# Will this change to a Trainium2 kernel pass its check?

The kernel runs 3 model parts in a row (f5, fnetb, gmlpl) on the 8 cores of one Trainium2 chip. It is written with Tile and Bass and kept as a source tree under src/, which a build step joins into one file. The check builds it, runs it in the instruction-level simulator with the race detector on, and compares the outputs with a reference. The source before the change passes.

## The change

~~~diff
--- a/src/f5/attention.py
+++ b/src/f5/attention.py
@@ -9,8 +9,8 @@
 def cols(q):
     return slice(q, 256, 2)
 class Attention:
-    def __init__(self, env, q, k, v, values):
-        self.env, self.nc, self.q, self.k, self.v, self.values = env, env.nc, q, k, v, values
+    def __init__(self, env, q, k, v):
+        self.env, self.nc, self.q, self.k, self.v = env, env.nc, q, k, v
         self.neg, self.rec = env.sb("neg_m", [128, 12]), env.sb("rec", [128, 2, 2, 1], F32)
         self.p = [env.sb(f"p{h}", [128, 6, C.T]) for h in range(2)]
         self.out = {g: env.sb(f"mix{g}", [128, 2, 128]) for g in range(3)}
@@ -50,7 +50,7 @@
             self.free[f"e{b}"] = self.weighed[unit] = s.mark("act", exp)
     def product(self, s, unit):
         (h, g), ps = UNITS[unit], self.o_ps[:, 0:260].rearrange("p (q h e) -> p q h e", q=2, h=2)
-        s.need("pe", self.weighed[unit], self.valued, self.free.get("o"))
+        s.need("pe", self.weighed[unit], self.free.get("o"))
         for j in range(2):
             for i in range(6):
                 mm = self.nc.tensor.matmul(ps[:, j, h, :], self.p[h][:, i, 256 * g:256 * g + 256][:, cols(j)], self.v[:, i, h, :], start=i == 0, stop=i == 5)
@@ -78,21 +78,14 @@
         env = self.env
         self.e_ps = [env.ps(f"e_ps{i}", 4 + i, (128, 2, 256)) for i in range(2)]
         self.m_ps, self.o_ps = env.ps("m_ps", 6, (1, 2, 128)), env.ps("o_ps", 7)
-        tiles = [*(t for head in self.q for t in head), *self.k, self.v, self.neg, self.rec, *self.p, *self.e_ps, self.m_ps, self.o_ps,
-                 "ident", "zeros", *self.values.tiles()]
+        tiles = [*(t for head in self.q for t in head), *self.k, self.v, self.neg, self.rec, *self.p, *self.e_ps, self.m_ps, self.o_ps, "ident", "zeros"]
         with Section(self.env, "attention", tiles) as s:
-            self.values.second(s, self.e_ps[1][:].rearrange("p a b -> p (a b)"))
             self.append(s, 0)
-            self.free["e1"] = self.values.take_second(s)
             for j in range(2):
                 self.maximum(s, 1, j)
             for unit in range(7):
                 if unit < 6:
                     self.weights(s, unit, (0, 2))
-                if unit == 0:
-                    turned, take = self.values.turn(s, self.o_ps[:])
-                    s.need("act", turned)
-                    self.free["o"] = self.valued = s.mark("act", take())
                 if unit < 4:
                     self.maximum(s, unit + 2, 0)
                 if unit == LAST_LATE + 1:
--- a/src/f5/block.py
+++ b/src/f5/block.py
@@ -1,12 +1,7 @@
 from src.common import ffn, norms, packed
-from src.common.cores import own_rows
 from src.common.env import ALU, BF
 from src.common.warm import warm
 from src.f5 import config as C
-def load_rows(env, group):
-    x = env.sb(f"x_{group.name}", [128, group.W])
-    env.stream.load(x, own_rows(x, env.ins["f5_x"], group.first, group.n_sets, env.pid, group.G))
-    return x
 def turn_mix(env, group, g, got, mixT, bank):
     nc, ps = env.nc, env.ps(f"got_ps{g}_{group.name}", bank, (128, 2, 128), BF)
     for q in range(2):
--- a/src/f5/config.py
+++ b/src/f5/config.py
@@ -21,21 +21,20 @@
 WUP = Blocks("wup", 8, HID, 1, "f5_mod", "f5_early")
 WDOWN = Blocks("wdown", 16, D, 4, "f5_front", "f5_early")
 WEIGHTS = [WO, WUP, WDOWN]
-BUFFERS = {"mod_rows": ([32, 512], F32), "mod_rest": ([32, 2, 512], F32), **{f"got{g}": ([128, 2, 128], BF) for g in range(3)},
+BUFFERS = {"mod_rows": ([32, 512], F32), **{f"xT{g}": ([128, 8, 256], BF) for g in (1, 2, 0)}, "mod_rest": ([32, 2, 512], F32), **{f"got{g}": ([128, 2, 128], BF) for g in range(3)},
            **{f"y{g}_all": ([128, 2, 768], BF) for g in (2, 1)}}
 REST_BUFFERS = {"y_early_all": ([128, 2, 1024], BF), "y_late_end": ([128, 4, 256], BF)}
 PLAN = [
     ("condr", 256, "start", "f5_front"), ("cond_t", 512, "start", "f5_front"), ("cond_s", 512, "start", "f5_front"),
     ("cond_c", 32, "start", "f5_qkv"), ("bmod", 2048, "start", "f5_qkv"), ("mod_mine", 2048, "start", "f5_front"),
-    ("mod_mine_b", 4096, "f5_mod", "f5_qkv"), ("vT0", 768, "f5_qkv", "f5_att"), ("vT1", 768, "f5_qkv", "f5_att"), ("mod_rows", 2048, "start", "f5_qkv"), ("mod_rest", 4096, "start", "f5_ffn"),
+    ("mod_mine_b", 4096, "f5_mod", "f5_qkv"), *((f"vT{_g}", 512, "f5_qkv", "f5_att") for _g in range(3)), ("mod_rows", 2048, "start", "f5_qkv"), ("mod_rest", 4096, "start", "f5_ffn"),
     ("mod_c", 32, "f5_mod", "f5_qkv"), ("mod1", 32, "f5_mod", "f5_qkv"), ("mod0", 32, "f5_mod", "f5_qkv"),
-    ("x_st0", 96, "start", "f5_qkv"), ("x_st1", 96, "start", "f5_qkv"), ("x_mv0", 32, "start", "f5_qkv"), ("x_mv1", 32, "start", "f5_qkv"),
-    ("xhat0", 2048, "x0", "f5_qkv"), ("xhat1", 2048, "x0", "f5_qkv"), ("xT0", 6144, "x0", "f5_att"), ("xT1", 6144, "x0", "f5_att"),
+    ("x_st", 96, "start", "f5_mod"), ("x_mv", 32, "start", "f5_mod"), ("x_own", 2048, "start", "f5_mod"), ("xhat", 2048, "start", "f5_mod"),
+    ("xT_own", 1536, "start", "f5_qkv"), *((f"xT{_g}", 4096, "start", "f5_qkv") for _g in range(3)),
     ("bqkv", 768, "start", "f5_qkv"), ("c_q", 32, "f5_mod", "f5_qkv"), ("c_k", 32, "f5_mod", "f5_qkv"), ("c_v", 32, "f5_mod", "f5_att"),
     ("cs", 768, "start", "f5_qkv"), ("csT", 1536, "f5_mod", "f5_qkv"), ("rope", 768, "f5_mod", "f5_qkv"),
     ("rope_f", 1536, "start", "f5_qkv"), ("cosT", 1536, "f5_mod", "f5_qkv"), ("sinT", 1536, "f5_mod", "f5_qkv"),
-    ("rope_c0", 768, "f5_qkv", "f5_qkv"), ("rope_c1", 768, "f5_qkv", "f5_qkv"),
-    ("rope_s0", 768, "f5_qkv", "f5_qkv"), ("rope_s1", 768, "f5_qkv", "f5_qkv"),
+    *((f"rope_{_n}{_i}", 512, "f5_qkv", "f5_qkv") for _n in "cs" for _i in range(2)),
     *((f"q_a{_h}{_g}", 512, "x1", "f5_att") for _h in range(2) for _g in range(3)),
     ("k_a0", 1536, "x1", "f5_att"), ("k_a1", 1536, "x1", "f5_att"),
     ("v_a", 1568, "x1", "f5_att"), ("neg_m", 32, "f5_att", "f5_att"),
@@ -44,14 +43,13 @@
 ]
 for _g, _b in ((LATE, "f5_ffn"), (EARLY, "f5_early")):
     _n, _w = _g.name, _g.W
-    PLAN += [(f"gate_a_{_n}", 4 * _w, "f5_att", _b), (f"gate_f_{_n}", 4 * _w, "f5_att", _b), (f"scale_{_n}", 4 * _w, "f5_att", _b), (f"shift_{_n}", 4 * _w, "f5_att", _b), (f"x_{_n}", 2 * _w, "f5_qkv" if _g is LATE else "f5_sent", _b),
+    PLAN += [(f"gate_a_{_n}", 4 * _w, "f5_att", _b), (f"gate_f_{_n}", 4 * _w, "f5_att", _b), (f"scale_{_n}", 4 * _w, "f5_att", _b), (f"shift_{_n}", 4 * _w, "f5_att", _b), (f"x_{_n}", 2 * _w, "f5_mod", _b),
              (f"mixT_{_n}", 16 * _g.rows, "f5_out", "f5_out" if _g is LATE else "f5_ffn"), (f"tmp_{_n}", 4 * _w, "f5_out", _b),
              (f"x1_{_n}", 4 * _w, "f5_out", _b), (f"h_{_n}", 2 * _w, "f5_out", _b),
              (f"y_{_n}", 2 * _w if _g is LATE else 2 * D, "f5_ffn", "gm_in")]
     PLAN += norms.plan(f"ln_{_n}", _g.G, "f5_out", _b) + ffn.plan(_n, _w, 2 * _w, "f5_out", _b)
 for _g in range(3):
     PLAN += [(f"mix{_g}", 512, "f5_att", "f5_out"), (f"got{_g}", 512, "start", "f5_out" if _g else "f5_ffn")]
-PLAN += [(f"x{_i}", 2048, "x0" if _i else "start", "f5_qkv") for _i in range(6)]
 PLAN += [(f"wmod{_m}", 2048, "start" if _m < 2 else "x0", "f5_mod" if _m < 2 else "f5_qkv") for _m in range(6)]
 PLAN += [(f"w{_n}", 2048, "x0", "f5_qkv") for _n in "kqv"] + [(f"w{_n}_m{_i}", 1024, "f5_qkv", "f5_att") for _n in "kqv" for _i in range(2)]
 for _w in WEIGHTS:
--- a/src/f5/front.py
+++ b/src/f5/front.py
@@ -1,31 +1,34 @@
+from concourse import bass
 from src.common import norms
+from src.common.cores import SET
 from src.common.env import ALU, BF
-from src.common.stream import SHORT
 from src.f5 import config as C
-def load(env, *tiles):
-    for i in tiles:
-        x = env.w.setdefault("x_tiles", {})[i] = env.sb(f"x{i}", [128, C.D])
-        env.stream.load(x, [(x[:], env.ins["f5_x"][128 * i:128 * i + 128, :])], run=SHORT if i >= 2 else None)
-class Front:
-    def __init__(self, env, xT):
-        self.env, self.xT, self.mv = env, xT, {}
-        self.st = [env.fp(f"x_st{i}", [128, 3, 6]) for i in range(2)]
-        for tile in self.st:
-            norms.floor(env.nc, tile[:, 2, :], C.EPS * C.D)
-    def measure(self, i):
-        nc, x, st = self.env.nc, self.env.w["x_tiles"][i], self.st[i % 2]
-        for u in range(2):
-            nc.vector.bn_stats(st[:, u, :], x[:, 512 * u:512 * u + 512])
-        mv = self.mv[i] = self.env.fp(f"x_mv{i % 2}", [128, 2])
-        nc.vector.bn_aggr(mv[:], st[:].rearrange("p a b -> p (a b)"))
-        norms.rstd(self.env, mv[:, 1:2])
-    def turn(self, i):
-        env, nc, mv = self.env, self.env.nc, self.mv[i]
-        xhat = env.sb(f"xhat{i % 2}", [128, C.D])
-        nc.vector.tensor_scalar(xhat[:], env.w["x_tiles"][i][:], mv[:, 0:1], mv[:, 1:2], ALU.subtract, ALU.mult)
-        ps = env.ps("x_t", 2 + i % 2, (128, 8, 128), BF)
-        for k in range(8):
-            nc.tensor.transpose(ps[:, k, :], xhat[:, k:C.D:8], env.consts.ident[:])
-        at = 128 * (i % 3)
-        nc.scalar.copy(self.xT[i // 3][:, :, at:at + 128], ps[:])
+SETS = (1, 2, 0)
+def load(env):
+    x = env.sb("x_own", [96, C.D])
+    view = env.ins["f5_x"].rearrange("(g s) c -> g s c", s=256)[:, bass.ds(env.pid * SET, SET), :]
+    env.stream.load(x, [(x[SET * j:SET * j + SET, :], view[g]) for j, g in enumerate(SETS)])
+    return x
+def send(env, ex, x):
+    nc, st, mv = env.nc, env.fp("x_st", [96, 3, 6]), env.fp("x_mv", [96, 2])
+    norms.floor(nc, st[:, 2, :], C.EPS * C.D)
+    for u in range(2):
+        nc.vector.bn_stats(st[:, u, :], x[:, 512 * u:512 * u + 512])
+    nc.vector.bn_aggr(mv[:], st[:].rearrange("p a b -> p (a b)"))
+    norms.rstd(env, mv[:, 1:2])
+    xhat, own, ps = env.sb("xhat", [96, C.D]), env.sb("xT_own", [128, 3, 8, SET]), env.ps("x_t", 2, (128, 8, 96), BF)
+    nc.vector.tensor_scalar(xhat[:], x[:], mv[:, 0:1], mv[:, 1:2], ALU.subtract, ALU.mult)
+    for k in range(8):
+        nc.tensor.transpose(ps[:, k, :], xhat[:, k:C.D:8], env.consts.ident[0:96, 0:96])
+    for part in (slice(0, 1), slice(1, 3)):
+        taken = nc.vector.tensor_copy(own[:, part], ps[:].rearrange("p k (j i) -> p j k i", i=SET)[:, part])
+        for j in range(part.start, part.stop):
+            ex.gather(f"xT{SETS[j]}", own[:, j].rearrange("p k i -> p (k i)"), "R p f -> S p R f")
+    return taken
+def keep(env, x):
+    for group, lo in ((C.LATE, 0), (C.EARLY, 64)):
+        out = env.w[f"own_{group.name}"] = env.sb(f"x_{group.name}", [128, group.W])
+        n, w = group.rows, group.W
+        for g in range(group.G):
+            env.nc.scalar.copy(out[n * g:n * g + n, :], x[lo:lo + n, w * g:w * g + w])
 
--- a/src/f5/layer.py
+++ b/src/f5/layer.py
@@ -9,77 +9,61 @@
 from src.f5 import block, config as C, front, modulation, qkv, rope
 BIASES = {"bo": "f5_b_o", "bup": "f5_b_up", "bdown": "f5_b_down"}
 HEAD = [
-    ("start", "x", lambda env: front.load(env, 0)), ("start", "cond", modulation.load), ("start", "bmod", modulation.load_bias),
-    ("x0", "m", lambda env: modulation.load_weights(env, 1)), ("x0", "x", lambda env: front.load(env, 1)),
-    ("x0", "m", lambda env: modulation.load_weights(env, 0)), ("x0", "x", lambda env: front.load(env, 2)),
-    ("x1", "x", lambda env: front.load(env, 3)), ("x1", "rope", rope.load), ("x1", "k", lambda env: qkv.load(env, "k")),
-    ("x1", "x", lambda env: front.load(env, 4)), ("x1", "q", lambda env: qkv.load(env, "q")), ("x1", "x", lambda env: front.load(env, 5)),
-    ("x1", "v", lambda env: qkv.load(env, "v")), ("x1", "bqkv", qkv.load_bias), ("x1", "m", lambda env: modulation.load_weights(env, 2, 5, 3, 4)),
-    *C.WO.entries("f5_w_o"),
+    ("start", "cond", modulation.load), ("start", "bmod", modulation.load_bias), ("start", "m", lambda env: modulation.load_weights(env, 1, 0)),
+    ("start", "x_own", front.load), *(("x0", n, lambda env, n=n: qkv.load(env, n)) for n in "kqv"), ("x0", "rope", rope.load), ("x0", "bqkv", qkv.load_bias),
+    ("x1", "m", lambda env: modulation.load_weights(env, 2, 5, 3, 4)), *C.WO.entries("f5_w_o"),
 ]
 def loads(rows, tables):
-    own = [(stage, f"own_{g.name}", lambda env, g=g: block.load_rows(env, g)) for stage, g in (("f5_qkv", C.LATE), ("f5_out", C.EARLY))]
     picks = ("f5_mod", "picks", lambda env: env.consts.load_picks(env))
     return [C.WUP.some("f5_w_up", (0, 1)), C.WUP.some("f5_w_up", (2, 3)), *rows[:8], picks, *tables, C.WUP.some("f5_w_up", (4, 5)),
-            C.WUP.some("f5_w_up", (6, 7)), *rows[8:], own[0], C.WDOWN.some("f5_w_down", (0,)), C.WDOWN.some("f5_w_down", (1,), run=SHORT), C.WDOWN.some("f5_w_down", (2, 3), "f5_sent"), own[1]]
+            C.WUP.some("f5_w_up", (6, 7)), *rows[8:], C.WDOWN.some("f5_w_down", (0,)), C.WDOWN.some("f5_w_down", (1,), run=SHORT), C.WDOWN.some("f5_w_down", (2, 3), "f5_sent")]
 def head(env, ex, heads):
     w = env.w
     q, k, v = heads
+    warm(env, 6, 6)
     qkv.fill(env, heads)
-    xT = [env.sb(f"xT{u}", [128, 8, 384]) for u in range(2)]
-    norm = front.Front(env, xT)
-    sc = modulation.silu_column(env, w["cond"], lambda: norm.measure(0))
+    sc = modulation.silu_column(env, w["cond"], lambda: None)
     product = modulation.Product(env, "mod_ps", 1, modulation.FIRST, turned=True)
     product.bias(w["bmod"])
     product.one(1)
-    mine, taken = modulation.first(env, product, sc, w["wmod"])
-    rows = modulation.send(ex, mine)
+    rows = modulation.send(ex, modulation.first(env, product, sc, w["wmod"]))
+    taken = front.send(env, ex, w["x_own"])
     env.stream.hold(taken)
     for name in ("x1", "f5_mod"):
         env.enter(name)
-    tables = rope.tables(env, *w["rope"])
     rest = modulation.Rest(env, w["bmod"])
-    warm(env, 2, 6)
-    norm.measure(1)
-    norm.turn(0)
-    warm(env, 4, 6)
-    norm.measure(2)
-    norm.turn(1)
-    warm(env, 3, 6)
-    norm.measure(3)
-    next(tables)
-    gain = modulation.gain_and_shift(env, rows)
-    next(gain)
-    norm.turn(2)
-    g1, m0 = run_to_end(gain)
-    tables = run_to_end(tables)
-    wk = qkv.scale(env, "k", g1)
-    projection = qkv.Projection(env, xT, *tables)
-    k0 = projection.begin(wk, 0, 384)
-    norm.turn(3)
-    norm.measure(4)
+    tables = run_to_end(rope.tables(env, *w["rope"]))
+    front.keep(env, w["x_own"])
+    warm(env, 10, 6)
+    g1, m0 = run_to_end(modulation.gain_and_shift(env, rows))
+    wk, wq = (qkv.scale(env, name, g1) for name in "kq")
+    wv = qkv.scale(env, "v", g1, by_act=True)
     ck, cq, cv = (qkv.column(env, name, w["bqkv"], m0, 1) for name in "kqv")
-    wq = qkv.scale(env, "q", g1)
-    norm.turn(4)
-    q0 = projection.begin(wq, 0, 256)
-    norm.measure(5)
-    projection.end(k0, ck, k)
-    norm.turn(5)
-    values = qkv.Values(env, xT, v, qkv.scale(env, "v", g1, by_act=True), cv)
-    q1 = projection.begin(wq, 256, 512)
-    projection.end(q0, cq, q)
+    warm(env, 8, 7)
+    xT = {g: ex[f"xT{g}"] for g in front.SETS}
+    projection, values = qkv.Projection(env, xT, *tables), qkv.Values(env, xT, v, wv, cv)
+    k1 = projection.begin(wk, 1)
+    q1 = projection.begin(wq, 1)
+    projection.end(k1, ck, k)
+    k2 = projection.begin(wk, 2)
+    projection.end(q1, cq, q)
+    values.project(1, 2)
+    k0 = projection.begin(wk, 0)
+    projection.end(k2, ck, k)
     for name in ("f5_front", "f5_qkv"):
         env.enter(name)
-    values.first(2)
-    k1 = projection.begin(wk, 384, 768)
-    projection.end(q1, cq, q)
+    q2 = projection.begin(wq, 2)
+    projection.end(k0, ck, k)
+    values.project(2, 2)
     rest.weights(sc, w["wmod"])
     rest.take(env)
-    q2 = projection.begin(wq, 512, 768)
-    projection.end(k1, ck, k)
+    q0 = projection.begin(wq, 0)
+    projection.end(q2, cq, q)
     rest = rest.send(env, ex)
-    attention = Attention(env, *heads, values)
-    projection.end(q2, cq, q, attention.start)
+    attention = Attention(env, *heads)
+    values.project(0, 4)
+    projection.end(q0, cq, q, attention.start)
+    values.turn(7)
     env.consts.pick(env)
     return attention, rest
 def run(env, ex):
--- a/src/f5/modulation.py
+++ b/src/f5/modulation.py
@@ -12,7 +12,7 @@
 def load_weights(env, *vectors):
     for m in vectors:
         w = env.w.setdefault("wmod", {})[m] = env.sb(f"wmod{m}", [128, 1024])
-        env.stream.load(w, [(w[:], env.ins["f5_w_mod"][:, 1024 * m:1024 * m + 1024])])
+        env.stream.load(w, [(w[:], env.ins["f5_w_mod"][:, 1024 * m:1024 * m + 1024])], env.nc.scalar if m in FIRST else None)
 def silu_column(env, cond, meanwhile):
     nc, k = env.nc, env.consts
     t, s = env.fp("cond_t", [1, 128]), env.fp("cond_s", [1, 128])
@@ -49,7 +49,8 @@
 def first(env, product, sc, w):
     product.weights(sc, w)
     mine = env.fp("mod_mine", [128, 512])
-    return mine, env.nc.scalar.copy(mine[:], product.ps[:])
+    env.nc.scalar.copy(mine[:], product.ps[:])
+    return mine
 def send(ex, mine):
     return ex.gather("mod_rows", mine[0:128:32, :], "R j c -> S (R j) c")
 class Rest:
--- a/src/f5/qkv.py
+++ b/src/f5/qkv.py
@@ -32,54 +32,42 @@
         env.nc.vector.memset(tile[64:128, :], 0.0)
     for tile in k:
         env.nc.gpsimd.memset(tile[64:65, :], 1.0)
+def project(nc, ps, w, xT):
+    out, x = ps[:, 0:256].rearrange("p (r i) -> p r i", r=8), xT[:].rearrange("p r (k i) -> p k r i", k=8)
+    for k in range(8):
+        mm = nc.tensor.matmul(out, w[k // 4][:, k % 4, :], x[:, k], start=k == 0, stop=k == 7)
+    return mm
 class Values:
     def __init__(self, env, xT, v, w, col):
         self.env, self.xT, self.v, self.w, self.col = env, xT, v, w, col
-        self.turned = [env.sb(f"vT{u}", [128, 384]) for u in range(2)]
-    def project(self, ps, u):
-        for k in range(8):
-            mm = self.env.nc.tensor.matmul(ps[:, 0:384], self.w[k // 4][:, k % 4, :], self.xT[u][:, k, :], start=k == 0, stop=k == 7)
-        return mm, lambda: self.env.nc.scalar.activation(self.turned[u][:], ps[:, 0:384], ACT.Identity, bias=self.col[:])
-    def first(self, bank):
-        self.project(self.env.ps("v_ps", bank), 0)[1]()
-    def tiles(self):
-        return [self.xT[1], self.v, *self.w, self.col, *self.turned]
-    def second(self, s, ps):
-        mm, self.take = self.project(ps, 1)
-        self.multiplied = s.mark("pe", mm)
-    def take_second(self, s):
-        s.need("act", self.multiplied)
-        self.taken = s.mark("act", self.take())
-        return self.taken
-    def turn(self, s, ps):
-        s.need("pe", self.taken)
-        ps = ps.bitcast(BF)[:, 0:768].rearrange("p (i n) -> p i n", i=6)
+        self.turned = [env.sb(f"vT{g}", [128, 256]) for g in range(3)]
+    def project(self, g, bank):
+        ps = self.env.ps(f"v_ps{g}", bank)
+        project(self.env.nc, ps, self.w, self.xT[g])
+        self.env.nc.scalar.activation(self.turned[g][:], ps[:, 0:256], ACT.Identity, bias=self.col[:])
+    def turn(self, bank):
+        ps = self.env.ps("v_t", bank, (128, 6, 128), BF)
         for i in range(6):
-            mm = self.env.nc.tensor.transpose(ps[:, i, :], self.turned[i // 3][:, 128 * (i % 3):128 * (i % 3) + 128], self.env.consts.ident[:])
-        return s.mark("pe", mm), lambda: self.env.nc.scalar.copy(self.v[:, :, :, 0:64], ps.rearrange("p i (h e) -> p i h e", h=2))
+            self.env.nc.tensor.transpose(ps[:, i, :], self.turned[i // 2][:, 128 * (i % 2):128 * (i % 2) + 128], self.env.consts.ident[:])
+        self.env.nc.scalar.copy(self.v[:, :, :, 0:64], ps[:].rearrange("p i (h e) -> p i h e", h=2))
 class Projection:
     def __init__(self, env, xT, cosT, sinT, rope):
         self.env, self.nc, self.xT, self.tables, self.rope, self.n = env, env.nc, xT, (cosT, sinT), rope, 0
-    def begin(self, w, lo, hi):
+    def begin(self, w, g):
         i, self.n = self.n % 2, self.n + 1
-        nc, ps, at = self.nc, self.env.ps(f"qk_ps{i}", 5 + i), lo
-        while at < hi:
-            u, first = divmod(at, 384)
-            size = min(384 - first, hi - at)
-            for k in range(8):
-                nc.tensor.matmul(ps[:, at - lo:at - lo + size], w[k // 4][:, k % 4, :], self.xT[u][:, k, first:first + size], start=k == 0, stop=k == 7)
-            at += size
-        return i, ps, lo, hi
+        ps = self.env.ps(f"qk_ps{i}", 5 + i)
+        project(self.nc, ps, w, self.xT[g])
+        return i, ps, g
     def end(self, begun, col, out, meanwhile=lambda: None):
-        i, ps, lo, hi = begun
-        nc, n, ps2 = self.nc, hi - lo, self.env.ps(f"rot_ps{i}", (7, 3)[i])
-        parts = [self.env.sb(f"rope_{name}{i}", [128, 384]) for name in "cs"]
+        i, ps, g = begun
+        nc, ps2 = self.nc, self.env.ps(f"rot_ps{i}", (7, 3)[i])
+        parts = [self.env.sb(f"rope_{name}{i}", [128, 256]) for name in "cs"]
         for part, table in zip(parts, self.tables):
-            nc.vector.scalar_tensor_tensor(part[:, 0:n], ps[:, 0:n], col[:], table[:, lo:hi], ALU.add, ALU.mult)
+            nc.vector.scalar_tensor_tensor(part[:], ps[:, 0:256], col[:], table[:, 256 * g:256 * g + 256], ALU.add, ALU.mult)
         meanwhile()
-        nc.tensor.matmul(ps2[:, 0:n], self.env.consts.ident[:], parts[0][:, 0:n], start=True, stop=False)
-        nc.tensor.matmul(ps2[:, 0:n], self.rope[:, 0:128], parts[1][:, 0:n], start=False, stop=True)
+        nc.tensor.matmul(ps2[:, 0:256], self.env.consts.ident[:], parts[0][:], start=True, stop=False)
+        nc.tensor.matmul(ps2[:, 0:256], self.rope[:, 0:128], parts[1][:], start=False, stop=True)
         for h in range(2):
-            rows = out[h][lo // 256][0:64, :] if isinstance(out[h], list) else out[h][0:64, lo:hi]
-            nc.scalar.copy(rows, ps2[64 * h:64 * h + 64, 0:n])
+            rows = out[h][g][0:64, :] if isinstance(out[h], list) else out[h][0:64, 256 * g:256 * g + 256]
+            nc.scalar.copy(rows, ps2[64 * h:64 * h + 64, 0:256])
 
~~~

## Review

The diff moves the f5 input from a full load per core to own rows, normalised, transposed and gathered as xT0 to xT2. Which files does the source tree hold, so that memory, stream, gather and section code can be found?

~~~text
$ wc -l src/*
     1 src/NAME
   206 src/build.py
    54 src/common/arena.py
    59 src/common/consts.py
     8 src/common/cores.py
    23 src/common/env.py
    42 src/common/exchange.py
    88 src/common/ffn.py
    50 src/common/norms.py
     6 src/common/order.py
    36 src/common/packed.py
    56 src/common/section.py
    85 src/common/split.py
    92 src/common/stream.py
     9 src/common/warm.py
   114 src/f5/attention.py
    58 src/f5/block.py
    58 src/f5/config.py
    30 src/f5/front.py
   141 src/f5/layer.py
   100 src/f5/modulation.py
    84 src/f5/qkv.py
    35 src/f5/rope.py
    39 src/fnetb/config.py
    35 src/fnetb/ffn.py
    34 src/fnetb/layer.py
    45 src/fnetb/mixing.py
    27 src/fnetb/tables.py
    26 src/gmlpl/config.py
    22 src/gmlpl/enter.py
    32 src/gmlpl/layer.py
    23 src/gmlpl/leave.py
    68 src/gmlpl/spatial.py
    68 src/gmlpl/tables.py
     8 src/main.py
    86 src/schedule.py
  1948 total
~~~

The listing gives src/common/stream.py 92 lines. On which queues do loads run, what does hold do, and what does the new third argument of load mean?

~~~text
$ cat -n src/common/stream.py | sed -n '1,80p'
1	from concourse import mybir
2	from src.common.env import F32
3	RING = 10
4	RUN = 2048
5	SHORT = 512
6	BIAS_ROWS = {
7	    "bout": ("bias", 0, 0, 1024),
8	    "bo": ("bias", 0, 1024, 1024), "bup": ("bias", 32, 0, 2048),
9	    "bdown": ("bias", 32, 2048, 1024), "bup0": ("bias", 0, 2048, 384), "bup1": ("bias", 0, 2432, 384),
10	    "bdown0": ("bias", 64, 0, 768), "bdown1": ("bias", 64, 768, 768),
11	    "bside": ("bias_gm", 0, 0, 384), "bgate": ("bias_gm", 0, 384, 384),
12	    **{f"{kind}{sub}": ("norms", 32 * sub, 768 * i, 768) for sub in range(2) for i, kind in enumerate(("ga", "ba", "gb", "bb"))},
13	    "g_in": ("norms", 64, 0, 1024), "b_in": ("norms", 64, 1024, 1024), "g_s": ("norms", 64, 2048, 384), "b_s": ("norms", 64, 2432, 384),
14	}
15	BIAS_BYTES = {"bias": 6144, "bias_gm": 1536, "norms": 6144}
16	class Stream:
17	    def __init__(self, env):
18	        self.env = env
19	        self.sems = [env.tc.alloc_semaphore(f"stream{i}") for i in range(RING)]
20	        self.n, self.gate = 0, None
21	    def load(self, tile, pieces, engine=None, run=None):
22	        if engine is self.env.nc.gpsimd:
23	            for dst, src in pieces:
24	                engine.dma_start(dst, src)
25	            return
26	        sem, gate, self.gate = self.sems[self.n % RING], self.gate, None
27	        self.n += 1
28	        with self.env.tc.tile_critical(name=f"load{self.n}", done={(sem, 16 * len(pieces)): [tile[:]]}) as section:
29	            self.behind(section, gate)
30	            for dst, src in pieces:
31	                (engine or self.env.nc.sync).dma_start(dst, src, max_dma_last_dim=run).then_inc(sem, 16)
32	    def store(self, out, in_, landed=None):
33	        self.behind(self.env.nc.sync.dma_start(out, in_, cond=self.env.pid == 0).ins, landed)
34	    def behind(self, later, landed):
35	        if landed is not None:
36	            info = mybir.DependencyInfo(mybir.DependencyClass.Sync, mybir.DependencyReason.DATA)
37	            self.env.tc.add_manual_dep(later, landed.ins.name, info, reason="the exchange has the DMA engines first")
38	    def hold(self, ins):
39	        self.gate = ins
40	    def row(self, name, src):
41	        tile_name, line, at, width = BIAS_ROWS[name]
42	        tile = self.env.bias[tile_name]
43	        view = tile[line:line + 1, at:at + width]
44	        engine = self.env.nc.gpsimd if tile_name == "norms" else self.env.nc.sync
45	        engine.dma_start(view, src.rearrange("(a n) -> a n", a=1))
46	        return Row(tile, view, self.env.consts.ones[line:line + 1, :])
47	class Row:
48	    def __init__(self, tile, view, ones):
49	        self.tile, self.view, self._ones = tile, view, ones
50	    def __call__(self, col, width):
51	        return self.view[:, col:col + width]
52	    def ones(self, n):
53	        return self._ones[:, 0:n]
54	class Blocks:
55	    def __init__(self, name, n_k, width, step, first, last):
56	        self.name, self.n_k, self.width, self.step, self.last = name, n_k, width, step, last
57	        n = n_k // step
58	        self.first = [first] * n if isinstance(first, str) else first
59	        self.tiles = [None] * n
60	    def plan(self):
61	        return [(f"{self.name}.{i}", 2 * self.step * self.width, first, self.last) for i, first in enumerate(self.first)]
62	    def entries(self, key, engine=None):
63	        stages = list(dict.fromkeys(self.first))
64	        return [(stage, self.name, lambda env, stage=stage: self.load(env, env.ins[key], stage, engine)) for stage in stages]
65	    def some(self, key, tiles, stage=None, run=None):
66	        return stage or self.first[tiles[0]], self.name, lambda env: self.load(env, env.ins[key], tiles=tiles, run=run)
67	    def load(self, env, src, stage=None, engine=None, tiles=None, run=None):
68	        for i, first in enumerate(self.first):
69	            if i in tiles if tiles else stage in (None, first):
70	                lo, tile = 128 * self.step * i, env.sb(f"{self.name}.{i}", [128, self.step, self.width])
71	                rows = src[lo:lo + 128 * self.step, :].rearrange("(k p) n -> p k n", p=128)
72	                pieces, cut = [(tile[:], rows)], run or (RUN if 2 * self.width > RUN else None)
73	                if cut:
74	                    pieces = [(tile[:, k, :], rows[:, k, :]) for k in range(self.step)]
75	                env.stream.load(tile, pieces, engine and getattr(env.nc, engine), cut)
76	                self.tiles[i] = tile
77	        return self
78	    def __call__(self, k, col, width):
79	        return self.tiles[k // self.step][:, k % self.step, col:col + width]
80	def spread_row(env, name, row, groups, bank):
~~~

The listing gives src/f5/layer.py 141 lines. In what order does the layer enter stages, exchange and run the head?

~~~text
$ cat -n src/f5/layer.py | sed -n '1,80p'
1	from src.common import norms
2	from src.common.env import ACT
3	from src.common.order import run as run_to_end
4	from src.common.stream import SHORT
5	from src.common.warm import warm
6	from src.fnetb import tables as fnetb_tables
7	from src.gmlpl import tables as gmlpl_tables
8	from src.f5.attention import Attention
9	from src.f5 import block, config as C, front, modulation, qkv, rope
10	BIASES = {"bo": "f5_b_o", "bup": "f5_b_up", "bdown": "f5_b_down"}
11	HEAD = [
12	    ("start", "x", lambda env: front.load(env, 0)), ("start", "cond", modulation.load), ("start", "bmod", modulation.load_bias),
13	    ("x0", "m", lambda env: modulation.load_weights(env, 1)), ("x0", "x", lambda env: front.load(env, 1)),
14	    ("x0", "m", lambda env: modulation.load_weights(env, 0)), ("x0", "x", lambda env: front.load(env, 2)),
15	    ("x1", "x", lambda env: front.load(env, 3)), ("x1", "rope", rope.load), ("x1", "k", lambda env: qkv.load(env, "k")),
16	    ("x1", "x", lambda env: front.load(env, 4)), ("x1", "q", lambda env: qkv.load(env, "q")), ("x1", "x", lambda env: front.load(env, 5)),
17	    ("x1", "v", lambda env: qkv.load(env, "v")), ("x1", "bqkv", qkv.load_bias), ("x1", "m", lambda env: modulation.load_weights(env, 2, 5, 3, 4)),
18	    *C.WO.entries("f5_w_o"),
19	]
20	def loads(rows, tables):
21	    own = [(stage, f"own_{g.name}", lambda env, g=g: block.load_rows(env, g)) for stage, g in (("f5_qkv", C.LATE), ("f5_out", C.EARLY))]
22	    picks = ("f5_mod", "picks", lambda env: env.consts.load_picks(env))
23	    return [C.WUP.some("f5_w_up", (0, 1)), C.WUP.some("f5_w_up", (2, 3)), *rows[:8], picks, *tables, C.WUP.some("f5_w_up", (4, 5)),
24	            C.WUP.some("f5_w_up", (6, 7)), *rows[8:], own[0], C.WDOWN.some("f5_w_down", (0,)), C.WDOWN.some("f5_w_down", (1,), run=SHORT), C.WDOWN.some("f5_w_down", (2, 3), "f5_sent"), own[1]]
25	def head(env, ex, heads):
26	    w = env.w
27	    q, k, v = heads
28	    qkv.fill(env, heads)
29	    xT = [env.sb(f"xT{u}", [128, 8, 384]) for u in range(2)]
30	    norm = front.Front(env, xT)
31	    sc = modulation.silu_column(env, w["cond"], lambda: norm.measure(0))
32	    product = modulation.Product(env, "mod_ps", 1, modulation.FIRST, turned=True)
33	    product.bias(w["bmod"])
34	    product.one(1)
35	    mine, taken = modulation.first(env, product, sc, w["wmod"])
36	    rows = modulation.send(ex, mine)
37	    env.stream.hold(taken)
38	    for name in ("x1", "f5_mod"):
39	        env.enter(name)
40	    tables = rope.tables(env, *w["rope"])
41	    rest = modulation.Rest(env, w["bmod"])
42	    warm(env, 2, 6)
43	    norm.measure(1)
44	    norm.turn(0)
45	    warm(env, 4, 6)
46	    norm.measure(2)
47	    norm.turn(1)
48	    warm(env, 3, 6)
49	    norm.measure(3)
50	    next(tables)
51	    gain = modulation.gain_and_shift(env, rows)
52	    next(gain)
53	    norm.turn(2)
54	    g1, m0 = run_to_end(gain)
55	    tables = run_to_end(tables)
56	    wk = qkv.scale(env, "k", g1)
57	    projection = qkv.Projection(env, xT, *tables)
58	    k0 = projection.begin(wk, 0, 384)
59	    norm.turn(3)
60	    norm.measure(4)
61	    ck, cq, cv = (qkv.column(env, name, w["bqkv"], m0, 1) for name in "kqv")
62	    wq = qkv.scale(env, "q", g1)
63	    norm.turn(4)
64	    q0 = projection.begin(wq, 0, 256)
65	    norm.measure(5)
66	    projection.end(k0, ck, k)
67	    norm.turn(5)
68	    values = qkv.Values(env, xT, v, qkv.scale(env, "v", g1, by_act=True), cv)
69	    q1 = projection.begin(wq, 256, 512)
70	    projection.end(q0, cq, q)
71	    for name in ("f5_front", "f5_qkv"):
72	        env.enter(name)
73	    values.first(2)
74	    k1 = projection.begin(wk, 384, 768)
75	    projection.end(q1, cq, q)
76	    rest.weights(sc, w["wmod"])
77	    rest.take(env)
78	    q2 = projection.begin(wq, 512, 768)
79	    projection.end(k1, ck, k)
80	    rest = rest.send(env, ex)
~~~

The listing gives src/schedule.py 86 lines. Which stages exist, in which order, and what does it place beside the f5 PLAN?

~~~text
$ cat -n src/schedule.py | sed -n '1,80p'
1	from src.common import consts
2	from src.common.arena import Arena
3	from src.common.env import Env
4	from src.common.exchange import round_of
5	from src.common.order import run as run_to_end
6	from src.common.stream import Stream
7	from src.common.warm import warm
8	from src.f5 import config as f5_config, layer as f5
9	from src.fnetb import config as fnetb_config, layer as fnetb, mixing, tables as fnetb_tables
10	from src.gmlpl import config as gmlpl_config, layer as gmlpl, tables as gmlpl_tables
11	STAGES = ["start", "x0", "x1", "f5_mod", "f5_front", "f5_qkv", "f5_att", "f5_sent", "f5_out", "f5_norm", "f5_ffn",
12	          "fn0_mix", "fn0_ffn", "fn0_rest", "f5_early", "fn1_mix", "fn1_ffn", "fn1_early", "gm_in", "gm_mix", "gm_out", "end"]
13	LIMIT = 212800
14	def run(tc, ins, outs):
15	    plan = consts.PLAN + f5_config.PLAN + fnetb_config.PLAN + gmlpl_config.PLAN
16	    with tc.sbuf_pool(name="sbuf", bufs=1) as sbuf, tc.psum_pool(name="psum", bufs=1) as psum:
17	        env = Env(tc, ins, outs, Arena(sbuf, psum, plan, STAGES, LIMIT))
18	        env.stream = Stream(env)
19	        biases, norms = {**f5.BIASES, **fnetb.BIASES, **gmlpl.BIASES}, {**fnetb.NORM_ROWS, **gmlpl.NORM_ROWS}
20	        rows = [("f5_mod", name, lambda env, n=name: env.stream.row(n, env.ins[biases[n]])) for name in biases]
21	        rows += [("f5_qkv", f"row_{name}", lambda env, n=name: env.stream.row(n, env.ins[norms[n]])) for name in norms]
22	        late = [("f5_front", "late consts", lambda env: env.consts.late(env))]
23	        env.loads = f5.HEAD + f5.loads(rows, gmlpl.EARLY_LOADS) + late + fnetb.LOADS + gmlpl.LOADS + fnetb.LAST_LOADS
24	        with tc.manual_schedule():
25	            with round_of(env, {**f5_config.BUFFERS, **fnetb_config.FIRST_BUFFERS}) as ex:
26	                env.consts = consts.Consts(env, lambda: env.enter("start"))
27	                env.enter("x0")
28	                every, late, early = f5.run(env, ex)
29	                fillers = (lambda: (next(early), fnetb_tables.affine(env, 0, "b", (4, 0)), warm(env, 3),
30	                                    fnetb_tables.affine(env, 1, "a", (2, 3)), warm(env, 7)), lambda: env.enter("f5_early"))
31	                slot = lambda s: every[s // 2][:, s % 2, :]
32	                warm(env, 6, 3)
33	                begun = mixing.begin(env, 0, slot, every[1])
34	                x, complete = fnetb.first(env, ex, slot, [every[1], every[0]], (late, 64, 512), begun, fillers)
35	                early = run_to_end(early)
36	                begun, landed = mixing.begin(env, 1, x[0], x[1][0]), ex.landed["x1_all1"]
37	                complete()
38	                warm(env, 6)
39	            with round_of(env, {**f5_config.REST_BUFFERS, **fnetb_config.LAST_BUFFERS, **gmlpl_config.BUFFERS}) as ex:
40	                fnetb.resume(env, landed, "fn1_mix")
41	                tail(env, ex, mixing.run(env, 1, *x, begun), every, late, early)
42	def tail(env, ex, x1, every, late, early):
43	    env.enter("fn1_ffn")
44	    folded, w = gmlpl_tables.Folded(env, 1), env.w
45	    w["folded"] = folded
46	    hot, cold = fnetb.last(env, ex, 1, x1, (0, 1, 2, 3, 4)), fnetb.last(env, ex, 0, x1, (5, 6, 0, 1, 5))
47	    next(hot)
48	    next(cold)
49	    f5.early_rows(env, early)
50	    fnetb.resume(env, ex.landed["m1_all1"], "fn1_early")
51	    warm(env, 4)
52	    fnetb_tables.affine(env, 1, "b", (3, 4))
53	    gmlpl_tables.norms(env, (5, 6))
54	    folded.scale("side", w["gm_side"][0])
55	    folded.join("side", w["gm_side"][0])
56	    folded.side_bias(*w["gm_side"], 3)
57	    warm(env, 8)
58	    next(hot)
59	    next(cold)
60	    f5.send_early(ex, early)
61	    fnetb.resume(env, ex.landed["m1_got1q0"], "gm_in")
62	    folded.scale("gate", w["gm_gate"][0], by_act=True)
63	    y1 = next(hot)
64	    gm = gmlpl.run(env, ex, y1, cold)
65	    next(gm)
66	    next(cold)
67	    folded.join("gate", w["gm_gate"][0])
68	    warm(env, 4)
69	    next(hot)
70	    next(hot, None)
71	    f5.store_late(env, every, 0, ex.landed["h_all"])
72	    next(gm)
73	    folded.gate_bias(*w["gm_gate"], 7)
74	    next(cold)
75	    next(gm)
76	    f5.store_late(env, every, 1, ex.landed["side_got"])
77	    next(cold)
78	    next(gm)
79	    f5.send_late_end(ex, late)
80	    next(cold, None)
~~~

Open hazards: semaphore counts, PSUM banks 2, 5, 6, 7, attention losing its waits. What ordering rules does Section apply?

~~~text
$ cat -n src/common/section.py | sed -n '1,56p'
1	from src.common.stream import Blocks, Row
2	SETS = 3
3	def claim(env, act, dve):
4	    env.nc.scalar.copy(act, env.consts.zeros[0:1, 0:1])
5	    env.nc.vector.memset(dve, 0.0)
6	class Section:
7	    def __init__(self, env, name, tiles):
8	        self.env, self.nc, self.name, self.tiles = env, env.nc, name, []
9	        for tile in tiles:
10	            self.touch(tile)
11	        if not hasattr(env, "section_sems"):
12	            env.section_sems = [{e: env.tc.alloc_semaphore(f"sec{i}_{e}") for e in ("pe", "act", "dve")} for i in range(SETS)]
13	            env.sections = 0
14	        self.sems = env.section_sems[env.sections % SETS]
15	        env.sections += 1
16	        self.engines = {"pe": env.nc.tensor, "act": env.nc.scalar, "dve": env.nc.vector}
17	        self.marked = dict.fromkeys(self.sems, 0)
18	        self.seen = {e: dict.fromkeys(self.sems, 0) for e in self.sems}
19	        self.done = {}
20	    def __enter__(self):
21	        self.guard = self.env.tc.tile_critical(name=self.name, done=self.done)
22	        self.guard.__enter__()
23	        return self
24	    def __exit__(self, *error):
25	        for engine, n in self.marked.items():
26	            if n and not error[0]:
27	                self.done.setdefault((self.sems[engine], n), []).extend(t[:] for t in self.tiles)
28	        return self.guard.__exit__(*error)
29	    def touch(self, used):
30	        if isinstance(used, str):
31	            used = [getattr(self.env.consts, used)]
32	        elif isinstance(used, Row):
33	            used = [used.tile, self.env.consts.ones]
34	        elif isinstance(used, Blocks):
35	            used = used.tiles
36	        else:
37	            used = [used]
38	        self.tiles += [tile for tile in used if all(tile is not t for t in self.tiles)]
39	    def mark(self, engine, instruction):
40	        instruction.then_inc(self.sems[engine], 1)
41	        self.marked[engine] += 1
42	        return engine, self.marked[engine]
43	    def need(self, engine, *tokens):
44	        latest = {}
45	        for token in tokens:
46	            if token is not None:
47	                latest[token[0]] = max(latest.get(token[0], 0), token[1])
48	        for source, value in latest.items():
49	            if self.seen[engine][source] < value:
50	                self.engines[engine].wait_ge(self.sems[source], value)
51	                self.seen[engine][source] = value
52	    def last(self, engine):
53	        return engine, self.marked[engine]
54	    def ready(self, token, *tiles):
55	        tiles = [t for tile in tiles for t in (tile.tiles if isinstance(tile, Blocks) else [tile])]
56	        self.done.setdefault((self.sems[token[0]], token[1]), []).extend(t[:] for t in tiles)
~~~

The diff edits attention so that the values leave the section. Which banks and marks does attention use, and what does start do?

~~~text
$ cat -n src/f5/attention.py | sed -n '1,80p'
1	from concourse import mybir
2	from src.common.env import ACT, ALU, F32
3	from src.common.section import Section
4	from src.common.warm import fill
5	from src.f5 import config as C
6	UNITS = [(h, g) for g in (1, 2, 0) for h in range(2)]
7	BUSY = {4: 0, 5: 1, 6: 2}
8	LAST_LATE = 3
9	def cols(q):
10	    return slice(q, 256, 2)
11	class Attention:
12	    def __init__(self, env, q, k, v, values):
13	        self.env, self.nc, self.q, self.k, self.v, self.values = env, env.nc, q, k, v, values
14	        self.neg, self.rec = env.sb("neg_m", [128, 12]), env.sb("rec", [128, 2, 2, 1], F32)
15	        self.p = [env.sb(f"p{h}", [128, 6, C.T]) for h in range(2)]
16	        self.out = {g: env.sb(f"mix{g}", [128, 2, 128]) for g in range(3)}
17	        self.s_ps = [env.ps(f"s_ps{i}", 2 * i, (128, 2, 512)) for i in range(2)]
18	        self.free = {}
19	        self.maxed, self.rowed, self.weighed, self.multiplied = {}, {}, {}, {}
20	        self.exps = 0
21	    def maximum(self, s, unit, j):
22	        (h, g), ps = UNITS[unit], self.s_ps[j]
23	        s.need("pe", self.free.get(f"s{j}"))
24	        for u in range(2):
25	            mm = self.nc.tensor.matmul(ps[:, u, 0:384], self.q[h][g][:, cols(j)], self.k[h][:, 384 * u:384 * u + 384], start=True, stop=True)
26	        s.need("dve", s.mark("pe", mm))
27	        at = 2 * unit + j
28	        red = self.nc.vector.tensor_reduce(self.neg[:, at:at + 1], ps[:, :, 0:384], mybir.AxisListType.XY, ALU.max, negate=True)
29	        self.free[f"s{j}"] = self.maxed[unit, j] = s.mark("dve", red)
30	    def append(self, s, unit):
31	        h, g = UNITS[unit]
32	        s.need("pe", self.maxed.get((unit, 0)), self.maxed.get((unit, 1)), self.free.get("m"))
33	        for j in range(2):
34	            mm = self.nc.tensor.matmul(self.m_ps[:, j, :], self.neg[:, 2 * unit + j:2 * unit + j + 1], self.env.consts.ident[:], start=True, stop=True)
35	        s.need("act", s.mark("pe", mm))
36	        row = self.q[h][g][64:65, :].rearrange("a (p q) -> a q p", q=2)
37	        self.free["m"] = self.rowed[unit] = s.mark("act", self.nc.scalar.copy(row, self.m_ps[:]))
38	    def weights(self, s, unit, tiles):
39	        h, g = UNITS[unit]
40	        tokens = slice(256 * g, 256 * g + 256)
41	        for i in tiles:
42	            b = self.exps % 2
43	            self.exps += 1
44	            s.need("pe", self.rowed[unit], self.free.get(f"e{b}"))
45	            for j in range(2):
46	                r = slice(128 * (i + j), 128 * (i + j) + 128)
47	                mm = self.nc.tensor.matmul(self.e_ps[b][:, j, :], self.k[h][:, r], self.q[h][g][:], start=True, stop=True)
48	            s.need("act", s.mark("pe", mm))
49	            exp = self.nc.scalar.activation(self.p[h][:, i:i + 2, tokens], self.e_ps[b][:], ACT.Exp, scale=0.125)
50	            self.free[f"e{b}"] = self.weighed[unit] = s.mark("act", exp)
51	    def product(self, s, unit):
52	        (h, g), ps = UNITS[unit], self.o_ps[:, 0:260].rearrange("p (q h e) -> p q h e", q=2, h=2)
53	        s.need("pe", self.weighed[unit], self.valued, self.free.get("o"))
54	        for j in range(2):
55	            for i in range(6):
56	                mm = self.nc.tensor.matmul(ps[:, j, h, :], self.p[h][:, i, 256 * g:256 * g + 256][:, cols(j)], self.v[:, i, h, :], start=i == 0, stop=i == 5)
57	        self.multiplied[unit] = s.mark("pe", mm)
58	    def finish(self, s, unit, out):
59	        ps = self.o_ps[:, 0:260].rearrange("p (q h e) -> p q h e", q=2, h=2)
60	        s.need("dve", self.multiplied[unit])
61	        s.need("dve", s.mark("dve", self.nc.vector.reciprocal(self.rec[:], ps[:, :, :, 64:65])))
62	        rec = self.rec[:].to_broadcast([128, 2, 2, 64])
63	        div = self.nc.vector.tensor_tensor(out[:].rearrange("p q (h e) -> p q h e", h=2), ps[:, :, :, 0:64], rec, ALU.mult)
64	        self.free["o"] = s.mark("dve", div)
65	        s.ready(self.free["o"], out)
66	    def close(self, s, unit):
67	        self.product(s, unit)
68	        h, g = UNITS[unit]
69	        if h == 1:
70	            self.finish(s, unit, self.out[g])
71	    def start(self):
72	        h, g = UNITS[0]
73	        with Section(self.env, "attention_0", [self.q[h][g], self.k[h], self.neg, *self.s_ps]) as s:
74	            for j in range(2):
75	                self.maximum(s, 0, j)
76	        self.free, self.maxed = {}, {}
77	    def run(self):
78	        env = self.env
79	        self.e_ps = [env.ps(f"e_ps{i}", 4 + i, (128, 2, 256)) for i in range(2)]
80	        self.m_ps, self.o_ps = env.ps("m_ps", 6, (1, 2, 128)), env.ps("o_ps", 7)
~~~

The projection now reads the gathered buffers. What do scale, column and open_heads do, and in which banks?

~~~text
$ cat -n src/f5/qkv.py | sed -n '1,80p'
1	from src.common.env import ACT, ALU, BF
2	from src.f5 import config as C
3	def load(env, name):
4	    w = env.w[f"w{name}"] = env.sb(f"w{name}", [128, 8, 128])
5	    env.stream.load(w, [(w[:].rearrange("p k n -> p (k n)"), env.ins[f"f5_w_{name}"].rearrange("(p k) n -> p (k n)", k=8))])
6	def load_bias(env):
7	    b = env.sb("bqkv", [1, 384])
8	    env.stream.load(b, [(b[0:1, 128 * i:128 * i + 128], env.ins[f"f5_b_{name}"].rearrange("(a n) -> a n", a=1)) for i, name in enumerate("qkv")], env.nc.scalar)
9	    return b
10	def scale(env, name, g1, by_act=False):
11	    w, out = env.w[f"w{name}"], [env.sb(f"w{name}_m{i}", [128, 4, 128]) for i in range(2)]
12	    for k in range(8):
13	        if by_act:
14	            env.nc.scalar.activation(out[k // 4][:, k % 4, :], w[:, k, :], ACT.Copy, scale=g1[:, k:k + 1])
15	        else:
16	            env.nc.vector.tensor_scalar(out[k // 4][:, k % 4, :], w[:, k, :], g1[:, k:k + 1], None, ALU.mult)
17	    return out
18	def column(env, name, b, m0, bank):
19	    nc, at, ps, col = env.nc, 128 * "qkv".index(name), env.ps(f"c_ps_{name}", bank, (128, 1)), env.fp(f"c_{name}", [128, 1])
20	    nc.tensor.matmul(ps[:], b[0:1, at:at + 128], env.consts.ones[0:1, 0:1], start=True, stop=False)
21	    for k in range(8):
22	        nc.tensor.matmul(ps[:], env.w[f"w{name}"][:, k, :], m0[:, k:k + 1], start=False, stop=k == 7)
23	    nc.scalar.copy(col[:], ps[:])
24	    return col
25	def open_heads(env):
26	    q = [[env.sb(f"q_a{h}{g}", [128, 256]) for g in range(3)] for h in range(2)]
27	    return q, [env.sb(f"k_a{h}", [128, C.T]) for h in range(2)], env.sb("v_a", [128, 6, 2, 65])
28	def fill(env, heads):
29	    q, k, v = heads
30	    env.nc.vector.memset(v[:, :, :, 64:65], 1.0)
31	    for tile in (*k, *(t for head in q for t in head)):
32	        env.nc.vector.memset(tile[64:128, :], 0.0)
33	    for tile in k:
34	        env.nc.gpsimd.memset(tile[64:65, :], 1.0)
35	class Values:
36	    def __init__(self, env, xT, v, w, col):
37	        self.env, self.xT, self.v, self.w, self.col = env, xT, v, w, col
38	        self.turned = [env.sb(f"vT{u}", [128, 384]) for u in range(2)]
39	    def project(self, ps, u):
40	        for k in range(8):
41	            mm = self.env.nc.tensor.matmul(ps[:, 0:384], self.w[k // 4][:, k % 4, :], self.xT[u][:, k, :], start=k == 0, stop=k == 7)
42	        return mm, lambda: self.env.nc.scalar.activation(self.turned[u][:], ps[:, 0:384], ACT.Identity, bias=self.col[:])
43	    def first(self, bank):
44	        self.project(self.env.ps("v_ps", bank), 0)[1]()
45	    def tiles(self):
46	        return [self.xT[1], self.v, *self.w, self.col, *self.turned]
47	    def second(self, s, ps):
48	        mm, self.take = self.project(ps, 1)
49	        self.multiplied = s.mark("pe", mm)
50	    def take_second(self, s):
51	        s.need("act", self.multiplied)
52	        self.taken = s.mark("act", self.take())
53	        return self.taken
54	    def turn(self, s, ps):
55	        s.need("pe", self.taken)
56	        ps = ps.bitcast(BF)[:, 0:768].rearrange("p (i n) -> p i n", i=6)
57	        for i in range(6):
58	            mm = self.env.nc.tensor.transpose(ps[:, i, :], self.turned[i // 3][:, 128 * (i % 3):128 * (i % 3) + 128], self.env.consts.ident[:])
59	        return s.mark("pe", mm), lambda: self.env.nc.scalar.copy(self.v[:, :, :, 0:64], ps.rearrange("p i (h e) -> p i h e", h=2))
60	class Projection:
61	    def __init__(self, env, xT, cosT, sinT, rope):
62	        self.env, self.nc, self.xT, self.tables, self.rope, self.n = env, env.nc, xT, (cosT, sinT), rope, 0
63	    def begin(self, w, lo, hi):
64	        i, self.n = self.n % 2, self.n + 1
65	        nc, ps, at = self.nc, self.env.ps(f"qk_ps{i}", 5 + i), lo
66	        while at < hi:
67	            u, first = divmod(at, 384)
68	            size = min(384 - first, hi - at)
69	            for k in range(8):
70	                nc.tensor.matmul(ps[:, at - lo:at - lo + size], w[k // 4][:, k % 4, :], self.xT[u][:, k, first:first + size], start=k == 0, stop=k == 7)
71	            at += size
72	        return i, ps, lo, hi
73	    def end(self, begun, col, out, meanwhile=lambda: None):
74	        i, ps, lo, hi = begun
75	        nc, n, ps2 = self.nc, hi - lo, self.env.ps(f"rot_ps{i}", (7, 3)[i])
76	        parts = [self.env.sb(f"rope_{name}{i}", [128, 384]) for name in "cs"]
77	        for part, table in zip(parts, self.tables):
78	            nc.vector.scalar_tensor_tensor(part[:, 0:n], ps[:, 0:n], col[:], table[:, lo:hi], ALU.add, ALU.mult)
79	        meanwhile()
80	        nc.tensor.matmul(ps2[:, 0:n], self.env.consts.ident[:], parts[0][:, 0:n], start=True, stop=False)
~~~

Stream reuses ten semaphores; with the new HEAD order load 11 (bqkv, scalar queue) reuses that of load 1 (cond). The semaphores of a critical section carry a done target such as 16 per piece. Which pages of docs explain reuse of a semaphore?

~~~text
$ grep -rnE 'tile_critical|done=|shared_outs|wait_inc|manual_schedule' docs
(library or docs, not printed)
~~~

The grep pointed to docs/trainium-docs/programming-models/02-tile.md, lines 118 to 194 for critical sections and manual schedule. What waits does a section with done add, and is a shared semaphore with several sections safe when two queues use it?

~~~text
$ cat -n docs/trainium-docs/programming-models/02-tile.md | sed -n '118,196p'
(library or docs, not printed)
~~~

Done semaphores order the increments of these loads after the earlier count, so load 11 behind load 1 is closed. By the call order, q0 is the sixth begin, so i is 1 and rot_ps1 takes bank 3, after Attention took banks 2 and 3 as s_ps1. What does Tile do with offset tiles on live bytes?

~~~text
$ grep -rnE 'offset=|same bytes|released|last use|deadlock|[Cc]ycle' docs/trainium-docs/programming-models/02-tile.md
(library or docs, not printed)
~~~

Lines 48 and 62 of 02-tile.md state that the first write of an offset tile waits for the last use of tiles written earlier on its bytes, and name a deadlock message. What do lines 46 to 66 say of a tile used again after its overlap was written?

~~~text
$ cat -n docs/trainium-docs/programming-models/02-tile.md | sed -n '46,66p'
(library or docs, not printed)
~~~

The start section writes s_ps1 inside meanwhile. Is s_ps1 used again in run of the attention after its line 80, behind the rotation matmul of the last end?

~~~text
$ cat -n src/f5/attention.py | sed -n '77,114p'
77	    def run(self):
78	        env = self.env
79	        self.e_ps = [env.ps(f"e_ps{i}", 4 + i, (128, 2, 256)) for i in range(2)]
80	        self.m_ps, self.o_ps = env.ps("m_ps", 6, (1, 2, 128)), env.ps("o_ps", 7)
81	        tiles = [*(t for head in self.q for t in head), *self.k, self.v, self.neg, self.rec, *self.p, *self.e_ps, self.m_ps, self.o_ps,
82	                 "ident", "zeros", *self.values.tiles()]
83	        with Section(self.env, "attention", tiles) as s:
84	            self.values.second(s, self.e_ps[1][:].rearrange("p a b -> p (a b)"))
85	            self.append(s, 0)
86	            self.free["e1"] = self.values.take_second(s)
87	            for j in range(2):
88	                self.maximum(s, 1, j)
89	            for unit in range(7):
90	                if unit < 6:
91	                    self.weights(s, unit, (0, 2))
92	                if unit == 0:
93	                    turned, take = self.values.turn(s, self.o_ps[:])
94	                    s.need("act", turned)
95	                    self.free["o"] = self.valued = s.mark("act", take())
96	                if unit < 4:
97	                    self.maximum(s, unit + 2, 0)
98	                if unit == LAST_LATE + 1:
99	                    self.close(s, LAST_LATE)
100	                if unit < 5:
101	                    self.append(s, unit + 1)
102	                if unit < 6:
103	                    self.weights(s, unit, (4,))
104	                if unit < 4:
105	                    self.maximum(s, unit + 2, 1)
106	                else:
107	                    s.need("pe", self.free["s0"], self.free["s1"])
108	                    mm = fill(self.env, BUSY[unit], self.s_ps[1][:, 0, :])
109	                if unit == 6:
110	                    s.ready(s.mark("pe", mm), *self.s_ps)
111	                    s.ready(self.free["s0"], *self.s_ps)
112	                if unit >= 1 and unit - 1 != LAST_LATE:
113	                    self.close(s, unit - 1)
114	        return self.out
~~~

Lines 84 to 114 of attention.py use s_ps[1] again in run, at maximum(s, 1, 1) in the loop of line 87 and in the fill of line 108. Line 48 of 02-tile.md orders overlapping tiles by first write and last use. Does the build find the cycle between s_ps1 and rot_ps1?

## Verdict

1. The change gathers normalised rows and begins six projections instead of five. begin alternates i = n % 2: k1 0, q1 1, k2 0, k0 1, q2 0, q0 1.
2. Formerly the last end, for q2, was the fifth (i 0), so rot_ps0 lay in bank 7. Now q0 has i 1, so rot_ps1 lies in bank 3 (qkv.py line 75).
3. Attention places s_ps1, [128, 2, 512] float32, at bank 2, so it covers banks 2 and 3 (attention.py line 17). end calls meanwhile, attention.start, before its two matmuls: s_ps1 is written first, then rot_ps1.
4. Tile delays the first write of rot_ps1 until the last use of s_ps1 (02-tile.md line 48). That use comes in run, lines 87 to 108, on the PE, which manual_schedule keeps in written order behind the rotation matmul. Each waits for the other. This risk weighs most and fires, likely as a refused build with a cycle.
5. The increment of the bqkv load thus waits for that of the cond load.
6. Closed: attention lost valued, but v is now written outside the section, ahead of it, and the body reads it, so Tile adds the wait.

Forecast: deadlock.

## The check

~~~text
tile_stack_f5_fnetb_gmlpl.py: 34 modules, 1739 lines
E   concourse.bass_interp.DeadlockException: Deadlock detected!
E   Tile rot_ps1_712 (needed by I-729, InstMatmult from src/f5/qkv.py:68) is waiting for a slot of tag 'offset=6144 bytes=2048 bufs=1 align_bytes=32' of pool 'psum' (bufs=1); live tiles on the bytes of that tag's free slots: s_ps1_701.
E   If tiles on the same bytes must be live at the same time, give one of them other bytes, for example with offset= or a larger ring window.
Core 0 deadlocked waiting for tile slot rot_ps1_712 (space=PSUM, bytes=262144, tag=Some("offset=6144 bytes=2048 bufs=1 align_bytes=32_psum_98")) in I-729
(cores stuck: [0]; every core's waits and its program are in check.log)
1 failed
~~~

## Finding the cause

The build did find the cycle: rot_ps1 at qkv.py line 68 waits for s_ps1 on bank 3. Which banks do the psum tiles of the changed src/f5 name, so that a bank free between end(q2) and attention.run can hold the last rotation?

~~~text
$ grep -rnE '\.ps\(|warm\(env|projection\.|values\.|Attention\(|def end|rest\.|rest = ' src/f5
src/f5/layer.py:23:    warm(env, 6, 6)
src/f5/layer.py:34:    rest = modulation.Rest(env, w["bmod"])
src/f5/layer.py:37:    warm(env, 10, 6)
src/f5/layer.py:42:    warm(env, 8, 7)
src/f5/layer.py:45:    k1 = projection.begin(wk, 1)
src/f5/layer.py:46:    q1 = projection.begin(wq, 1)
src/f5/layer.py:47:    projection.end(k1, ck, k)
src/f5/layer.py:48:    k2 = projection.begin(wk, 2)
src/f5/layer.py:49:    projection.end(q1, cq, q)
src/f5/layer.py:50:    values.project(1, 2)
src/f5/layer.py:51:    k0 = projection.begin(wk, 0)
src/f5/layer.py:52:    projection.end(k2, ck, k)
src/f5/layer.py:55:    q2 = projection.begin(wq, 2)
src/f5/layer.py:56:    projection.end(k0, ck, k)
src/f5/layer.py:57:    values.project(2, 2)
src/f5/layer.py:58:    rest.weights(sc, w["wmod"])
src/f5/layer.py:59:    rest.take(env)
src/f5/layer.py:60:    q0 = projection.begin(wq, 0)
src/f5/layer.py:61:    projection.end(q2, cq, q)
src/f5/layer.py:62:    rest = rest.send(env, ex)
src/f5/layer.py:63:    attention = Attention(env, *heads)
src/f5/layer.py:64:    values.project(0, 4)
src/f5/layer.py:65:    projection.end(q0, cq, q, attention.start)
src/f5/layer.py:66:    values.turn(7)
src/f5/layer.py:72:    attention, rest = head(env, ex, heads)
src/f5/layer.py:85:                     lambda: (spread(C.LATE, 5, "gate_f", 7), warm(env, 6, 2)))
src/f5/layer.py:86:    early = block.run(env, C.EARLY, [got[0]], mod["early"], w, dict(got=(3,), out=1, norm=0, ffn=(5, 6, 2, 2, 2, 3)), 0, 3, lambda: warm(env, 6))
src/f5/layer.py:104:    warm(env, 2, 2)
src/f5/front.py:19:    xhat, own, ps = env.sb("xhat", [96, C.D]), env.sb("xT_own", [128, 3, 8, SET]), env.ps("x_t", 2, (128, 8, 96), BF)
src/f5/rope.py:22:    ps = env.ps("cs_t", 5, (64, 6, 128), BF)
src/f5/rope.py:32:            ps = env.ps(f"cs_{i}{u}", (6, 7, 1, 3)[2 * i + u])
src/f5/block.py:6:    nc, ps = env.nc, env.ps(f"got_ps{g}_{group.name}", bank, (128, 2, 128), BF)
src/f5/block.py:18:            warm(env, 2, 3)
src/f5/block.py:19:    ps = env.ps(f"o_ps_{name}", banks["out"])
src/f5/block.py:31:    warm(env, before)
src/f5/attention.py:17:        self.s_ps = [env.ps(f"s_ps{i}", 2 * i, (128, 2, 512)) for i in range(2)]
src/f5/attention.py:79:        self.e_ps = [env.ps(f"e_ps{i}", 4 + i, (128, 2, 256)) for i in range(2)]
src/f5/attention.py:80:        self.m_ps, self.o_ps = env.ps("m_ps", 6, (1, 2, 128)), env.ps("o_ps", 7)
src/f5/qkv.py:19:    nc, at, ps, col = env.nc, 128 * "qkv".index(name), env.ps(f"c_ps_{name}", bank, (128, 1)), env.fp(f"c_{name}", [128, 1])
src/f5/qkv.py:45:        ps = self.env.ps(f"v_ps{g}", bank)
(48 lines in all)
~~~

Bank 5 holds qk_ps0, whose q2 use ends in end(q2) at line 61, and later e_ps1 from attention.py line 79; lines 62 to 66 use banks 4, 6 (qk_ps1 of q0) and 7, and the scores banks 0 to 3. Does the last rotation in bank 5 remove the cycle, and does the rest of the check pass?

The message names rot_ps1, needed by the matmul at src/f5/qkv.py line 68, waiting for the PSUM bytes at offset 6144 (bank 3), where s_ps1 is live. Attention places s_ps1 over banks 2 and 3. The change makes six begins (k1, q1, k2, k0, q2, q0), so the last has i 1, and end picks bank 3 from (7, 3)[i]. Before, the last of five was q2 with i 0 and bank 7. At layer.py line 65 end runs attention.start first, which writes s_ps1, and then writes rot_ps1. Tile waits there for the last use of s_ps1, but that use lies in attention.run, later in the fixed PE order. The sixth projection, ended with attention.start, set the cycle off.

~~~diff
--- a/src/f5/layer.py
+++ b/src/f5/layer.py
@@ -62,7 +62,7 @@
     rest = rest.send(env, ex)
     attention = Attention(env, *heads)
     values.project(0, 4)
-    projection.end(q0, cq, q, attention.start)
+    projection.end(q0, cq, q, attention.start, 5)
     values.turn(7)
     env.consts.pick(env)
     return attention, rest
--- a/src/f5/qkv.py
+++ b/src/f5/qkv.py
@@ -58,9 +58,9 @@
         ps = self.env.ps(f"qk_ps{i}", 5 + i)
         project(self.nc, ps, w, self.xT[g])
         return i, ps, g
-    def end(self, begun, col, out, meanwhile=lambda: None):
+    def end(self, begun, col, out, meanwhile=lambda: None, bank=None):
         i, ps, g = begun
-        nc, ps2 = self.nc, self.env.ps(f"rot_ps{i}", (7, 3)[i])
+        nc, ps2 = self.nc, self.env.ps(f"rot_ps{i}", bank or (7, 3)[i])
         parts = [self.env.sb(f"rope_{name}{i}", [128, 256]) for name in "cs"]
         for part, table in zip(parts, self.tables):
             nc.vector.scalar_tensor_tensor(part[:], ps[:, 0:256], col[:], table[:, 256 * g:256 * g + 256], ALU.add, ALU.mult)
~~~

The build should get past rot_ps1, since bank 5 is free once the vector engine has read q2 and e_ps1 is written only later, in attention.run. The check likely passes; what stays uncertain is the runtime part of the new gathers, which has not run yet.

~~~text
tile_stack_f5_fnetb_gmlpl.py: 34 modules, 1739 lines
Relative error of output 0 in the simulator: 2.361e-03
Relative error of output 1 in the simulator: 4.540e-03
Relative error of output 2 in the simulator: 6.138e-03
1 passed
~~~

The fix was run again with one part left out at a time (lines of the changed kernel):
- src/f5/layer.py:65: needed; without it: E   concourse.bass_interp.DeadlockException: Deadlock detected!
- src/f5/qkv.py:61: needed; without it: E   NameError: name 'bank' is not defined
- src/f5/qkv.py:63: needed; without it: E   concourse.bass_interp.DeadlockException: Deadlock detected!

## Why

The changed head begins six projections where the source before it began five, so the last one, q0, gets i = 1 and end in src/f5/qkv.py places rot_ps1 in bank 3. Attention places s_ps1 over banks 2 and 3. At src/f5/layer.py line 65, end calls attention.start, which writes s_ps1, before the matmul that writes rot_ps1; attention.run, called later, uses s_ps1 again. The build stopped with rot_ps1 waiting for a slot while s_ps1 was live. With the last rotation in bank 5 the check passed; without the changed argument at layer.py line 65 it deadlocked again. In these runs, a last rotation written between two uses of s_ps1 failed in bank 3, which s_ps1 covers, and held in a bank outside it: 7 before the change, 5 in the version that passed.

Read before the verdict: src/common/stream.py:1-80, src/f5/layer.py:1-80, src/schedule.py:1-80, src/common/section.py:1-56, src/f5/attention.py:1-80, src/f5/qkv.py:1-80, docs/trainium-docs/programming-models/02-tile.md:118-196, docs/trainium-docs/programming-models/02-tile.md:46-66, src/f5/attention.py:77-114.
